# Will this change to a Trainium2 kernel pass its check?

The kernel runs 3 model parts in a row (bertl, mixerl, mpt1b) on the 8 cores of one Trainium2 chip. It is written with Tile and Bass and kept as a source tree under src/, which a build step joins into one file. The check builds it, runs it in the instruction-level simulator with the race detector on, and compares the outputs with a reference. The source before the change passes.

## The change

~~~diff
--- a/src/bertl/ffn.py
+++ b/src/bertl/ffn.py
@@ -1,33 +1,37 @@
 from src.bertl.config import UNIT_TILES
 from src.common.arena import Banks
 from src.common.dims import BF16, KT, P
-from src.common.mlp import Shared
+from src.common.mlp import Joint, Shared
 from src.common.tokens import KEPT, REST
 def receive(k):
-    tiles = [k.arena.sb(f"other_{name}", [P, KT, n], BF16) for name, n in (("kept", KEPT), ("rest", REST))]
-    k.put(other_kept=tiles[0], other_rest=tiles[1])
+    tiles = [k.arena.sb("other_kept", [P, KT, KEPT], BF16), k.arena.sb("both_rest", [P, 2, KT, REST], BF16)]
+    k.put(other_kept=tiles[0], both_rest=tiles[1])
     return tiles
 class Ffn:
-    def __init__(self, k):
-        self.k, self.sets = k, {}
-        self.banks = Banks(k.arena, (2, 3, 4, 5, 6, 7))
+    def __init__(self, k, hT):
+        self.k, self.banks = k, Banks(k.arena, (2, 3, 4, 5, 6, 7))
         self.w_up = [k.stream.take(f"wup{u}.{a}") for u in range(2) for a in range(2)]
-    def share(self, name, hT):
-        k = self.k
-        self.sets[name] = Shared(k, name, hT, k.take(f"other_{name}"), UNIT_TILES)
-        self.sets[name].swap()
-    def up(self, name, which):
-        self.sets[name].up(which, self.w_up, "bup", self.banks)
-    def ups_done(self):
+        self.kept = Shared(k, "kept", hT, k.take("other_kept"), UNIT_TILES)
+        self.kept.swap()
+    def up_kept(self, which):
+        self.kept.up(which, self.w_up, "bup", self.banks)
+    def share_rest(self, rest):
+        self.rest = Joint(self.k, "rest", self.k.take("both_rest"), UNIT_TILES)
+        rest.to_features(self.rest.both[:, 0])
+        self.rest.swap()
+    def down_kept(self):
+        self.w_down = [self.k.stream.take(f"wdown{j}") for j in range(4)]
+        self.kept.down_other(self.w_down, self.banks)
+    def total_kept(self):
+        total = self.kept.down_own(self.w_down, self.banks, "bdown", (0, 1), self.kept.hT)
+        self.kept.add_back(total)
+        return total
+    def up_rest(self):
+        self.rest.up(self.w_up, "bup", self.banks)
         self.k.stream.free(4)
-    def take_down(self):
-        self.w_down = [self.k.stream.take(f"wdown{j}") for j in range(4)]
-    def down_other(self, name, banks=None):
-        self.sets[name].down_other(self.w_down, banks or self.banks)
-    def down_own(self, name, sum_banks, banks=None, act_only=False):
-        part = self.sets[name]
-        part.act_only = act_only
-        return part.down_own(self.w_down, banks or self.banks, "bdown", sum_banks, part.hT)
-    def add_back(self, name, total):
-        self.sets[name].add_back(total)
+    def down_rest_units(self):
+        return self.rest.down_units(self.w_down, "bdown", Banks(self.k.arena, (2, 3, 4, 5)), (6, 7))
+    def send_rest(self):
+        self.rest.send_back()
+        self.k.stream.free(4)
 
--- a/src/bertl/layer.py
+++ b/src/bertl/layer.py
@@ -17,19 +17,15 @@
     parts = proj.begin(k)
     k.consts.make_table(1, 3)
     k.rows.spread(("gm0", "bm0", "gt", "bt"), Banks(k.arena, (0, 1, 2, 3)))
-    k.warm.run(8, 0)
+    k.warm.run(3, 0)
     hT, rest = proj.run(k, attention, parts)
-    ffn = Ffn(k)
-    ffn.share("kept", hT)
-    ffn.up("kept", 0)
-    ffn.share("rest", rest.to_features())
-    ffn.up("kept", 1)
+    ffn = Ffn(k, hT)
+    ffn.up_kept(0)
+    ffn.share_rest(rest)
+    ffn.up_kept(1)
     mixerl_tokens.load(k)
     k.stream.issue(6)
-    ffn.take_down()
-    ffn.down_other("kept")
+    ffn.down_kept()
     mixerl_tokens.prepare(k)
-    total = ffn.down_own("kept", (0, 1))
-    ffn.add_back("kept", total)
-    return *rows(k, "kept", total), ffn
+    return *rows(k, "kept", ffn.total_kept()), ffn
 
--- a/src/bertl/plan.py
+++ b/src/bertl/plan.py
@@ -3,7 +3,6 @@
 from src.common.dims import D, KT
 from src.common.loads import deep_chunks, interleaved, wide_chunks
 from src.common.tokens import BLOCK, KEPT, REST
-SETS = (("kept", KEPT, "b.down"), ("rest", REST, "b.rest"))
 BUFS = [
     *(Buf(f"xs{t}", D * 2, "b.load", "b.load") for t in range(TT)),
     Buf("xT", KT * BLOCK * 2, "b.load", "b.attn"),
@@ -19,15 +18,18 @@
     Buf("x_rest", D * 2, "b.load", "b.proj"),
         Buf("n_kept", D * 2, "b.proj", "b.proj"),
     Buf("n_rest", D * 2, "b.proj", "b.up"),
-    *(Buf(f"hT_{n}", KT * t * 2, "b.proj", last) for n, t, last in SETS),
-    *(Buf(f"other_{n}", KT * t * 2, "b.attn", last) for n, t, last in SETS),
-    *(Buf(f"hid_{n}{i}", UNIT_TILES * t * 2, "b.proj", last) for n, t, last in SETS for i in range(2)),
-    *(Buf(f"back_{n}", KT * t * 2, "b.proj", last) for n, t, last in SETS),
-    *(Buf(f"{f}_{n}", KT * t * 2, "b.down", last) for n, t, last in SETS for f in ("forth", "zT")),
+    *(Buf(f"{n}_kept", KT * KEPT * 2, "b.proj", "b.down") for n in ("hT", "back")),
+    Buf("other_kept", KT * KEPT * 2, "b.attn", "b.down"),
+    *(Buf(f"hid_kept{i}", UNIT_TILES * KEPT * 2, "b.proj", "b.down") for i in range(2)),
+    *(Buf(f"{n}_kept", KT * KEPT * 2, "b.down", "b.down") for n in ("forth", "zT")),
+    Buf("both_rest", 2 * KT * REST * 2, "b.attn", "b.rest"),
+    Buf("hid_rest", 2 * UNIT_TILES * REST * 2, "b.up", "b.rest"),
+    Buf("back_rest", KT * REST * 2, "b.up", "m.up"),
+    *(Buf(f"{n}_rest", KT * REST * 2, "b.late", "m.up") for n in ("forth", "zT")),
     *(Buf(n, D * 2, "b.proj", "m.up") for n in ("gm0", "bm0")),
     Buf("packed_rows", 5 * D * 2, "b.load", "b.proj"),
     Buf("y_kept", D * 2, "b.out", "m.up"),
-    Buf("y_rest", D * 2, "m.join", "m.up"),
+    Buf("y_rest", D * 2, "m.up", "m.down"),
 ]
 def loads(k):
     ins = k.ins
--- a/src/bertl/proj.py
+++ b/src/bertl/proj.py
@@ -26,10 +26,8 @@
         self.n = self.k.arena.sb(f"n_{self.name}", [P, D], BF16)
         self.stats.normalize(self.n[: self.rows, HALVES[0]], self.ps[0][: self.rows])
         self.stats.normalize_act(self.n[: self.rows, HALVES[1]], self.ps[1][: self.rows])
-    def to_features(self):
-        hT = self.k.arena.sb(f"hT_{self.name}", [P, KT, self.rows], BF16)
-        to_features(self.k, hT, self.n, self.rows, self.places, "ga", "ba")
-        return hT
+    def to_features(self, out):
+        to_features(self.k, out, self.n, self.rows, self.places, "ga", "ba")
 def begin(k):
     parts = [Part(k, "kept", (4, 5), (0, 1)), Part(k, "rest", (6, 7), (2, 3))]
     for part in parts:
@@ -42,7 +40,8 @@
     kept.project(mix_kept, w)
     kept.normalize()
     rest.project(mix_rest, w)
-    hT = kept.to_features()
+    hT = k.arena.sb("hT_kept", [P, KT, KEPT], BF16)
+    kept.to_features(hT)
     rest.normalize()
     k.stream.free(2)
     return hT, rest
--- a/src/common/mlp.py
+++ b/src/common/mlp.py
@@ -25,7 +25,7 @@
         self.hid = [k.arena.sb(f"hid_{name}{i}", [P, units, self.tokens], BF16) for i in range(2)]
         self.back = k.arena.sb(f"back_{name}", [P, TILES, self.tokens], BF16)
     def swap(self):
-        self.arrival = self.k.pair.swap(self.other, self.hT, [self.back])
+        self.arrival = self.k.pair.swap((self.other, self.other[:]), (self.hT, self.hT[:]), [self.back])
     def up(self, which, chunks, bias, banks):
         if which:
             self.arrival.wait(self.k.nc.tensor)
@@ -39,7 +39,7 @@
             else:
                 k.nc.vector.tensor_copy(out=part[:, m, :], in_=ps)
         down(k, chunks, self.hid[1], banks, copy)
-        self.arrival = k.pair.swap(self.back, part)
+        self.arrival = k.pair.swap((self.back, self.back[:]), (part, part[:]))
     def down_own(self, chunks, banks, bias, sum_banks, residual=None):
         k = self.k
         out = k.arena.sb(f"zT_{self.name}", [P, TILES, self.tokens], BF16)
@@ -60,4 +60,46 @@
         self.arrival.wait(self.k.nc.tensor)
         for m in range(TILES):
             total.add(self.back, m, last=m % (TILES // 2) == TILES // 2 - 1)
+class Joint:
+    def __init__(self, k, name, both, units):
+        self.k, self.name, self.both = k, name, both
+        self.tokens = both.shape[3]
+        self.hid = k.arena.sb(f"hid_{name}", [P, units, 2, self.tokens], BF16)
+        self.back = k.arena.sb(f"back_{name}", [P, TILES, self.tokens], BF16)
+    def swap(self):
+        self.arrival = self.k.pair.swap((self.both, self.both[:, 1]), (self.both, self.both[:, 0]), [self.back])
+    def up(self, chunks, bias, banks):
+        k = self.k
+        self.arrival.wait(k.nc.tensor)
+        for m in range(self.hid.shape[1]):
+            w, cols = chunks[2 * (m // TILES) : 2 * (m // TILES) + 2], slice(m % TILES * P, (m % TILES + 1) * P)
+            ps = banks.tile([P, 2, self.tokens], F32, "up")
+            accumulate(k, ps[:], [(w[kt // ROWS][:, kt % ROWS, cols], self.both[:, :, kt, :]) for kt in range(2 * ROWS)])
+            k.nc.scalar.activation(out=self.hid[:, m], in_=ps[:], func=ACT.Gelu_apprx_tanh, bias=k.consts.column(bias, m))
+    def down_units(self, chunks, bias, banks, sum_banks):
+        k = self.k
+        self.part = k.arena.sb(f"forth_{self.name}", [P, TILES, self.tokens], BF16)
+        self.out = k.arena.sb(f"zT_{self.name}", [P, TILES, self.tokens], BF16)
+        self.total = TokenSum(k, self.tokens, sum_banks)
+        def unit(m):
+            cols, kts = slice(m * P, (m + 1) * P), range(self.hid.shape[1])
+            ps = banks.tile([P, 2, self.tokens], F32, "dn")
+            for kt in kts:
+                w = chunks[kt // ROWS][:, kt % ROWS, cols]
+                k.nc.tensor.matmul(ps[:], lhsT=w, rhs=self.hid[:, kt], start=kt == 0, stop=False)
+            k.nc.tensor.matmul(ps[:, 0], lhsT=k.consts.ident[:], rhs=self.both[:, 0, m, :], start=False, stop=True)
+            k.nc.scalar.activation(out=self.out[:, m, :], in_=ps[:, 0], func=ACT.Identity, bias=k.consts.column(bias, m))
+            k.nc.scalar.copy(out=self.part[:, m, :], in_=ps[:, 1])
+            if m >= LAG:
+                self.total.add(self.out, m - LAG)
+        return [lambda m=m: unit(m) for m in range(TILES)]
+    def send_back(self):
+        for m in range(TILES - LAG, TILES):
+            self.total.add(self.out, m)
+        self.arrival = self.k.pair.swap((self.back, self.back[:]), (self.part, self.part[:]))
+    def add_back(self):
+        self.arrival.wait(self.k.nc.tensor)
+        for m in range(TILES):
+            self.total.add(self.back, m, last=m % (TILES // 2) == TILES // 2 - 1)
+        return self.total
 
--- a/src/common/pair.py
+++ b/src/common/pair.py
@@ -7,9 +7,10 @@
     def swap(self, out, src, releases=()):
         sends = self.k.sends
         arrived = sends.arrival()
-        with sends.section(ENGINES, [src, out], releases) as pool:
+        tiles = [out[0]] if out[0] is src[0] else [src[0], out[0]]
+        with sends.section(ENGINES, tiles, releases) as pool:
             for arm in pool.switch_core_id(n=ARMS):
                 pid, routing_id, mask = route(arm, rank_of(arm) ^ 1, ENGINES)
-                pool.remote_dma(out[:], src[:], arrived, sends.sem, pid, routing_id, mask)
-        return Arrival(arrived, ENGINES, out)
+                pool.remote_dma(out[1], src[1], arrived, sends.sem, pid, routing_id, mask)
+        return Arrival(arrived, ENGINES, out[0])
 
--- a/src/mixerl/tokens.py
+++ b/src/mixerl/tokens.py
@@ -60,7 +60,7 @@
     k.stream.free()
     wtd = k.take("wtd")
     t_out = k.arena.sb("t_out", [KEPT, CORES, P], BF16)
-    banks = Banks(k.arena, [6, 7])
+    banks = Banks(k.arena, [0, 1])
     for half in range(2):
         ps = banks.tile([KEPT, 4, P], F32, "td")
         for i in range(4):
--- a/src/schedule.py
+++ b/src/schedule.py
@@ -7,7 +7,7 @@
 from src.common.consts import Consts
 from src.common.dims import CHUNK_BYTES
 from src.common.exchange import Exchange
-from src.common.order import ENGINES
+from src.common.order import ENGINES, emit
 from src.common.pair import Pair
 from src.common.rows import Rows
 from src.common.stages import STAGES
@@ -56,29 +56,28 @@
     k.stream.add_late()
     k.stream.issue(3)
     arrival = mixerl_tokens.scatter(k, y)
-    ffn.up("rest", 0)
-    ffn.up("rest", 1)
-    ffn.ups_done()
-    ffn.down_other("rest")
+    ffn.up_rest()
+    units = ffn.down_rest_units()
+    emit(*units[:4])
     arrival = mixerl_tokens.mix(k, arrival)
-    total = ffn.down_own("rest", (6, 7), Banks(k.arena, (2, 3, 4, 5)), act_only=True)
-    ffn.add_back("rest", total)
-    k.warm.run(5, 1)
-    k.stream.free(4)
-    arrival.wait(k.nc.gpsimd)
-    kept_out.send(y, y[:KEPT, :])
+    emit(*units[4:])
+    ffn.send_rest()
+    k.warm.run(12, 1)
     def after_join(join):
         k.stream.issue(after=join)
-        y_rest, rest_out = bertl_rows(k, "rest", total, act=False)
+        kept_out.send(y, y[:KEPT, :])
+    def rest_rows():
+        y_rest, rest_out = bertl_rows(k, "rest", ffn.rest.add_back(), act=False)
         rest_out.send(y_rest, y_rest[:REST, :])
-        kept_out.store()
-        rest_out.store()
+        folded.fold(range(4))
+        outs.append(rest_out)
+    outs = [kept_out]
     folded = Folded(k)
-    fillers = [lambda: folded.fold(range(4)), lambda: folded.fold(range(4, 8))]
-    y1, stats, y1_out = mixerl.channel_mix(k, y, arrival, after_join, fillers)
+    y1, stats, y1_out = mixerl.channel_mix(k, y, arrival, after_join, [rest_rows, lambda: folded.fold(range(4, 8))])
     def after_gather(arrival):
-        arrival.wait(k.nc.gpsimd)
+        arrival.wait(k.nc.gpsimd, k.nc.sync)
         y1_out.send(y1, y1[:, :])
-        y1_out.store()
+        for rows in (*outs, y1_out):
+            rows.store()
     mpt1b.run(k, y1, stats, folded, after_gather)
 
~~~

## Review

The change joins the own and the other rest tokens into one tile, moves PSUM banks in mixerl/tokens.py and moves waits in schedule.py. Which files make up src/?

~~~text
$ wc -l src/*
    1 src/NAME
   72 src/bertl/attention.py
   11 src/bertl/config.py
   32 src/bertl/ffn.py
   34 src/bertl/layer.py
   20 src/bertl/load_x.py
   30 src/bertl/mix.py
   19 src/bertl/out.py
   35 src/bertl/plan.py
   48 src/bertl/proj.py
   45 src/bertl/qkv.py
   43 src/bertl/scores.py
  206 src/build.py
   59 src/common/arena.py
   26 src/common/arrival.py
   49 src/common/consts.py
   15 src/common/cores.py
   14 src/common/dims.py
   21 src/common/exchange.py
   11 src/common/linear.py
   14 src/common/loads.py
   62 src/common/mlp.py
   29 src/common/norm.py
   19 src/common/order.py
   12 src/common/outputs.py
   14 src/common/pair.py
   22 src/common/root.py
   23 src/common/rows.py
   20 src/common/stages.py
   28 src/common/state.py
   54 src/common/stream.py
   15 src/common/tokens.py
   28 src/common/transpose.py
   10 src/common/warm.py
   23 src/main.py
   48 src/mixerl/channels.py
    9 src/mixerl/layer.py
   36 src/mixerl/plan.py
   75 src/mixerl/tokens.py
   27 src/mpt1b/layer.py
   54 src/mpt1b/mlp.py
   39 src/mpt1b/norm.py
   24 src/mpt1b/plan.py
   83 src/schedule.py
 1559 total
~~~

The listing shows 44 files, schedule.py at 83 lines holding the top-level order. In what order do the stages, banks and waits run before the change?

~~~text
$ cat -n src/schedule.py | sed -n '1,80p'
1	from src.bertl import layer as bertl
2	from src.bertl import load_x
3	from src.bertl import plan as bertl_plan
4	from src.bertl.out import rows as bertl_rows
5	from src.common.arena import Banks, Buf, open_arena
6	from src.common.arrival import Sends
7	from src.common.consts import Consts
8	from src.common.dims import CHUNK_BYTES
9	from src.common.exchange import Exchange
10	from src.common.order import ENGINES
11	from src.common.pair import Pair
12	from src.common.rows import Rows
13	from src.common.stages import STAGES
14	from src.common.state import Kernel
15	from src.common.stream import Stream
16	from src.common.tokens import KEPT, REST
17	from src.common.warm import Warm
18	from src.mixerl import layer as mixerl
19	from src.mixerl import plan as mixerl_plan
20	from src.mixerl import tokens as mixerl_tokens
21	from src.mpt1b import layer as mpt1b
22	from src.mpt1b.mlp import Folded
23	from src.mpt1b import plan as mpt1b_plan
24	SLOTS, LATE_SLOTS = 14, 4
25	LATE_FROM = "b.out"
26	ROWS = {"bo": "bertl_b_o", "gm0": "bertl_g_m", "bm0": "bertl_b_m", "gt": "mixerl_g_t0", "bt": "mixerl_b_t0"}
27	def common_bufs():
28	    first, last = STAGES[0], STAGES[-1]
29	    bufs = [Buf(f"ring{i}", CHUNK_BYTES, first, last) for i in range(SLOTS)]
30	    bufs += [Buf(f"ring{SLOTS + i}", CHUNK_BYTES, LATE_FROM, last) for i in range(LATE_SLOTS)]
31	    bufs += [Buf("ident", 256, first, last), Buf("ones", 256, first, last), Buf("zeros", 1024, first, last), Buf("opening", 64, first, last), Buf("col_rows", 512, first, "b.proj"), Buf("minus_half", 4, first, last)]
32	    bufs += [Buf("col_table0", 512, first, last), Buf("col_table1", 512, first, last)]
33	    return bufs
34	def run(tc, ins, outs):
35	    k = Kernel(tc, ins, outs)
36	    bufs = common_bufs() + bertl_plan.BUFS + mixerl_plan.BUFS + mpt1b_plan.BUFS
37	    with open_arena(tc, bufs, STAGES) as arena, tc.tile_pool(name="scratch", bufs=4) as scratch, tc.manual_schedule(engines=ENGINES):
38	        k.arena, k.scratch = arena, scratch
39	        k.sends, k.exchange, k.pair, k.warm = Sends(k), Exchange(k), Pair(k), Warm(k)
40	        k.stream = Stream(k, bertl_plan.loads(k) + mixerl_plan.loads(k) + mpt1b_plan.loads(k), SLOTS, LATE_SLOTS)
41	        loads(k)
42	        layers(k)
43	def loads(k):
44	    k.consts, k.rows = Consts(k), Rows(k, ROWS)
45	    k.consts.load_table(0, k.nc.scalar)
46	    pid = k.nc.sync.partition_id()
47	    load_x.load_block(k, pid)
48	    k.stream.issue(3)
49	    load_x.load_own(k, pid, *k.rows.pieces())
50	    k.stream.issue(2)
51	    k.consts.load_table(1, k.nc.sync)
52	    k.stream.issue(8)
53	    k.stream.hold()
54	def layers(k):
55	    y, kept_out, ffn = bertl.start(k)
56	    k.stream.add_late()
57	    k.stream.issue(3)
58	    arrival = mixerl_tokens.scatter(k, y)
59	    ffn.up("rest", 0)
60	    ffn.up("rest", 1)
61	    ffn.ups_done()
62	    ffn.down_other("rest")
63	    arrival = mixerl_tokens.mix(k, arrival)
64	    total = ffn.down_own("rest", (6, 7), Banks(k.arena, (2, 3, 4, 5)), act_only=True)
65	    ffn.add_back("rest", total)
66	    k.warm.run(5, 1)
67	    k.stream.free(4)
68	    arrival.wait(k.nc.gpsimd)
69	    kept_out.send(y, y[:KEPT, :])
70	    def after_join(join):
71	        k.stream.issue(after=join)
72	        y_rest, rest_out = bertl_rows(k, "rest", total, act=False)
73	        rest_out.send(y_rest, y_rest[:REST, :])
74	        kept_out.store()
75	        rest_out.store()
76	    folded = Folded(k)
77	    fillers = [lambda: folded.fold(range(4)), lambda: folded.fold(range(4, 8))]
78	    y1, stats, y1_out = mixerl.channel_mix(k, y, arrival, after_join, fillers)
79	    def after_gather(arrival):
80	        arrival.wait(k.nc.gpsimd)
~~~

schedule.py lines 54-78 give the order of work up to channel_mix. Where do the MixerL token phase's tiles and PSUM banks get allocated, and what does mix do on each engine?

~~~text
$ cat -n src/mixerl/tokens.py | sed -n '1,75p'
1	from src.common.arena import Banks
2	from src.common.dims import ACT, BF16, CHUNK, CORES, D, F32, P
3	from src.common.linear import accumulate
4	from src.common.norm import RowStats, gain_bias_rows
5	from src.common.stream import load as stream_load
6	from src.common.tokens import KEPT, KEPT_PIECES, rows_of_one
7	from src.mpt1b import norm as mpt1b_norm
8	EPS = 1e-6
9	HT = 4
10	def receive_channels(k):
11	    tile = k.arena.sb("h0A", [KEPT, CORES, P], BF16)
12	    k.put(h0A=tile)
13	    return tile
14	def receive_other(k):
15	    tile = k.arena.sb("h2_other", [P, D // P, KEPT], BF16)
16	    k.put(h2_other=tile)
17	    return tile
18	def load(k):
19	    raw, pid = k.arena.sb("wtd", [P, HT, 768], BF16), k.nc.sync.partition_id()
20	    bias = k.arena.sb("btd", [KEPT, 1], BF16)
21	    column = k.ins["mixerl_b_td0"][:].unsqueeze(1)
22	    pieces = [(bias[first : first + n, :], rows_of_one(column, n, base, pid)) for first, n, base in KEPT_PIECES]
23	    pieces.append((raw[:], k.ins["mixerl_w_td0"].rearrange("(k p) n -> p k n", p=P)))
24	    stream_load(k, k.tc.alloc_semaphore("wtd"), [raw, bias], pieces)
25	    k.put(wtd_raw=raw, btd=bias)
26	def prepare(k):
27	    nc, arena = k.nc, k.arena
28	    raw = k.take("wtd_raw")
29	    own = arena.sb("wtd_own", [P, HT, CORES, KEPT], BF16)
30	    for h in range(HT):
31	        for first, n, base in KEPT_PIECES:
32	            picked = raw[:, h, base : base + CORES * n].rearrange("p (s i) -> p s i", i=n)
33	            nc.gpsimd.tensor_copy(out=own[:, h, :, first : first + n], in_=picked)
34	    k.put(wtd=own)
35	def scatter(k, y):
36	    stats = RowStats(k, KEPT, 2)
37	    stats.add(y[:KEPT])
38	    stats.finish(EPS)
39	    h = k.arena.sb("h0", [KEPT, D], BF16)
40	    gain, bias = k.rows["gt"], k.rows["bt"]
41	    for half in range(2):
42	        cols = slice(half * CHUNK, (half + 1) * CHUNK)
43	        stats.normalize(h[:, cols], y[:KEPT, cols])
44	        gain_bias_rows(k, h[:, cols], h[:, cols], gain[:KEPT, cols], bias[:KEPT, cols])
45	    out, t_in = k.take("h0A"), k.arena.sb("t_in", [KEPT, CORES, P], BF16)
46	    src = (h, h[:].rearrange("p (s c) -> p s c", s=CORES))
47	    arrival = k.exchange.all_to_all((out, out[:]), src, "R p S c -> S p R c", [t_in])
48	    k.put(t_in=t_in)
49	    return arrival
50	def mix(k, arrival):
51	    nc, h = k.nc, arrival.tile
52	    arrival.wait(nc.tensor)
53	    w = k.stream.take("wtu")
54	    gT = k.arena.sb("gT", [P, HT, P], BF16)
55	    banks = Banks(k.arena, [2, 3, 4, 5])
56	    for m in range(HT):
57	        ps = banks.tile([P, P], F32, "tu")
58	        accumulate(k, ps[:], [(w[:, r, m * P : (m + 1) * P], h[:, r, :]) for r in range(CORES)])
59	        nc.scalar.activation(out=gT[:, m, :], in_=ps[:], func=ACT.Gelu_apprx_tanh, bias=k.consts.column("btu", m))
60	    k.stream.free()
61	    wtd = k.take("wtd")
62	    t_out = k.arena.sb("t_out", [KEPT, CORES, P], BF16)
63	    banks = Banks(k.arena, [6, 7])
64	    for half in range(2):
65	        ps = banks.tile([KEPT, 4, P], F32, "td")
66	        for i in range(4):
67	            s = 4 * half + i
68	            accumulate(k, ps[:, i, :], [(wtd[:, m, s, :], gT[:, m, :]) for m in range(HT)])
69	        if half:
70	            nc.scalar.copy(out=t_out[:, 4:, :], in_=ps[:])
71	        else:
72	            nc.vector.tensor_copy(out=t_out[:, :4, :], in_=ps[:])
73	    t_in = k.take("t_in")
74	    releases = [mpt1b_norm.receive_tokens(k), receive_other(k)]
75	    return k.exchange.all_to_all((t_in, t_in[:]), (t_out, t_out[:]), "R p S c -> S p R c", releases)
~~~

The change passes rest_rows as the first filler of channel_mix and gives after_join a different body. When does channel_mix call each filler, and on which banks?

~~~text
$ cat -n src/mixerl/channels.py | sed -n '1,48p'
1	from src.common.arena import Banks
2	from src.common.dims import ALU, BF16, CHUNK, D, F32, KT, P
3	from src.common.mlp import Shared
4	from src.common.norm import RowStats
5	from src.common.tokens import KEPT
6	from src.common.transpose import to_features
7	from src.mixerl.tokens import EPS
8	def join(k, y, arrival):
9	    nc = k.nc
10	    x2 = k.arena.sb("x2", [KEPT, D], F32)
11	    stats = RowStats(k, KEPT, 2)
12	    arrival.wait(nc.vector)
13	    t, bias = arrival.tile[:].rearrange("p r c -> p (r c)"), k.take("btd")
14	    for half in range(2):
15	        cols = slice(half * CHUNK, (half + 1) * CHUNK)
16	        add = nc.vector.scalar_tensor_tensor(out=x2[:, cols], in0=t[:, cols], scalar=bias[:], in1=y[:KEPT, cols], op0=ALU.add, op1=ALU.add)
17	        stats.add(x2[:, cols])
18	    stats.finish(EPS, shift=True)
19	    n = k.arena.sb("n2", [KEPT, D], BF16)
20	    stats.normalize(n[:, :CHUNK], x2[:, :CHUNK])
21	    stats.normalize_act(n[:, CHUNK:], x2[:, CHUNK:])
22	    hT = k.arena.sb("h2T", [P, KT, KEPT], BF16)
23	    to_features(k, hT, n, KEPT, (0, 1), "gc", "bc")
24	    shared = Shared(k, "mixer", hT, k.take("h2_other"), 16, act_only=True)
25	    shared.swap()
26	    return x2, shared, add
27	def mlp(k, x2, shared, fillers):
28	    nc = k.nc
29	    banks = Banks(k.arena, (2, 3, 4, 5, 6, 7))
30	    w = [k.stream.take(f"cup{u}.{a}") for u in range(2) for a in range(2)]
31	    shared.up(0, w, "cup", Banks(k.arena, (2, 3, 4, 5)))
32	    fillers[0]()
33	    shared.up(1, w, "cup", banks)
34	    fillers[1]()
35	    k.stream.free(4)
36	    w = [k.stream.take(f"cdown{j}") for j in range(4)]
37	    shared.down_other(w, banks)
38	    total = shared.down_own(w, banks, "cdown", (0, 1))
39	    shared.add_back(total)
40	    k.warm.run(9, 2)
41	    k.stream.free(4)
42	    y1 = k.arena.sb("y1", [KEPT, D], BF16)
43	    stats = RowStats(k, KEPT, 2)
44	    for h in range(2):
45	        cols = slice(h * CHUNK, (h + 1) * CHUNK)
46	        nc.vector.tensor_tensor(out=y1[:, cols], in0=x2[:, cols], in1=total.half(h), op=ALU.add)
47	        stats.add(y1[:, cols])
48	    return y1, stats
~~~

The change adds class Joint to mlp.py and reuses TokenSum and LAG from it. What do Shared and down do before the change?

~~~text
$ cat -n src/common/mlp.py | sed -n '1,62p'
1	from src.common.dims import ACT, BF16, F32, P
2	from src.common.linear import accumulate
3	from src.common.loads import ROWS
4	from src.common.transpose import TokenSum
5	TILES = 8
6	LAG = 2
7	def up(k, chunks, hT, hid, bias, banks):
8	    kts = range(2 * ROWS)
9	    for m in range(hid.shape[1]):
10	        w, cols = chunks[2 * (m // TILES) : 2 * (m // TILES) + 2], slice(m % TILES * P, (m % TILES + 1) * P)
11	        ps = banks.tile([P, hid.shape[2]], F32, "up")
12	        accumulate(k, ps[:], [(w[kt // ROWS][:, kt % ROWS, cols], hT[:, kt, :]) for kt in kts])
13	        k.nc.scalar.activation(out=hid[:, m, :], in_=ps[:], func=ACT.Gelu_apprx_tanh, bias=k.consts.column(bias, m))
14	def down(k, chunks, hid, banks, evacuate, residual=None):
15	    for m in range(TILES):
16	        cols = slice(m * P, (m + 1) * P)
17	        ps = banks.tile([P, hid.shape[2]], F32, "dn")
18	        pairs = [(k.consts.ident[:], residual[:, m, :])] if residual is not None else []
19	        accumulate(k, ps[:], pairs + [(chunks[kt // ROWS][:, kt % ROWS, cols], hid[:, kt, :]) for kt in range(hid.shape[1])])
20	        evacuate(m, ps[:])
21	class Shared:
22	    def __init__(self, k, name, hT, other, units, act_only=False):
23	        self.k, self.name, self.hT, self.other, self.act_only = k, name, hT, other, act_only
24	        self.tokens = hT.shape[2]
25	        self.hid = [k.arena.sb(f"hid_{name}{i}", [P, units, self.tokens], BF16) for i in range(2)]
26	        self.back = k.arena.sb(f"back_{name}", [P, TILES, self.tokens], BF16)
27	    def swap(self):
28	        self.arrival = self.k.pair.swap(self.other, self.hT, [self.back])
29	    def up(self, which, chunks, bias, banks):
30	        if which:
31	            self.arrival.wait(self.k.nc.tensor)
32	        up(self.k, chunks, (self.hT, self.other)[which], self.hid[which], bias, banks)
33	    def down_other(self, chunks, banks):
34	        k = self.k
35	        part = k.arena.sb(f"forth_{self.name}", [P, TILES, self.tokens], BF16)
36	        def copy(m, ps):
37	            if m % 2 or self.act_only:
38	                k.nc.scalar.copy(out=part[:, m, :], in_=ps)
39	            else:
40	                k.nc.vector.tensor_copy(out=part[:, m, :], in_=ps)
41	        down(k, chunks, self.hid[1], banks, copy)
42	        self.arrival = k.pair.swap(self.back, part)
43	    def down_own(self, chunks, banks, bias, sum_banks, residual=None):
44	        k = self.k
45	        out = k.arena.sb(f"zT_{self.name}", [P, TILES, self.tokens], BF16)
46	        total = TokenSum(k, self.tokens, sum_banks)
47	        def add_bias(m, ps):
48	            b = k.consts.column(bias, m)
49	            if m % 2 or self.act_only:
50	                k.nc.scalar.activation(out=out[:, m, :], in_=ps, func=ACT.Identity, bias=b)
51	            else:
52	                k.nc.vector.tensor_scalar_add(out[:, m, :], ps, b)
53	            if m >= LAG:
54	                total.add(out, m - LAG)
55	        down(k, chunks, self.hid[0], banks, add_bias, residual)
56	        for m in range(TILES - LAG, TILES):
57	            total.add(out, m)
58	        return total
59	    def add_back(self, total):
60	        self.arrival.wait(self.k.nc.tensor)
61	        for m in range(TILES):
62	            total.add(self.back, m, last=m % (TILES // 2) == TILES // 2 - 1)
~~~

Pair.swap in the change takes pairs of a tile and a slice, and builds the section's tile list from them. How do Sends.section, its releases and the arrival semaphores work?

~~~text
$ cat -n src/common/arrival.py | sed -n '1,26p'
1	class Sends:
2	    def __init__(self, k):
3	        self.k, self.sem, self.count = k, k.tc.alloc_semaphore("sent"), 0
4	    def arrival(self):
5	        self.count += 1
6	        return self.k.tc.alloc_semaphore(f"arrived{self.count}", fresh=True)
7	    def section(self, increments, tiles, releases=()):
8	        return Send(self.k, self.sem, increments, tiles, releases)
9	class Send:
10	    def __init__(self, k, sem, increments, tiles, releases):
11	        self.k, self.releases = k, releases
12	        self.critical = k.tc.tile_critical(done={(sem, increments): [*tiles, *releases]})
13	    def __enter__(self):
14	        self.critical.__enter__()
15	        pool = self.k.nc.gpsimd
16	        if self.releases:
17	            pool.clobber_nop([pool.lower_ap(t[:]) for t in self.releases])
18	        return pool
19	    def __exit__(self, *exc):
20	        return self.critical.__exit__(*exc)
21	class Arrival:
22	    def __init__(self, sem, count, tile):
23	        self.sem, self.count, self.tile = sem, count, tile
24	    def wait(self, *engines):
25	        for engine in engines:
26	            engine.wait_ge(self.sem, engine.to_reg(self.count), synchronizes=[engine.lower_ap(self.tile[:])])
~~~

mlp.py 7-62, tokens.py 50-75 and channels.py 27-48 show the bank use. Hazards: bank clashes with held 6 and 7 or new 0 and 1, ps[:, 1] closing without stop, ring slot order, both_rest halves. Which slot does stream.free release?

~~~text
$ cat -n src/common/stream.py | sed -n '1,54p'
1	from collections import deque
2	from dataclasses import dataclass
3	from concourse import mybir
4	from src.common.dims import BF16
5	DMA_INC = 16
6	WAIT = mybir.DependencyInfo(mybir.DependencyClass.Sync, mybir.DependencyReason.DATA)
7	@dataclass(frozen=True)
8	class Load:
9	    name: str
10	    shape: tuple
11	    pieces: tuple
12	def load(k, sem, tiles, pieces, engine=None, after=None):
13	    engine = engine or k.nc.sync
14	    with k.tc.tile_critical(done={(sem, DMA_INC * len(pieces)): tiles}) as section:
15	        for out, source in pieces:
16	            engine.dma_start(out=out, in_=source).then_inc(sem, DMA_INC)
17	    if after is not None:
18	        k.tc.add_manual_dep(section, after.ins.name, WAIT)
19	class Stream:
20	    def __init__(self, k, loads, slots, late):
21	        self.k, self.loads = k, list(loads)
22	        self.sems = [k.tc.alloc_semaphore(f"slot{i}") for i in range(slots + late)]
23	        self.free_slots, self.late = deque(range(slots)), range(slots, slots + late)
24	        self.used, self.tiles = deque(), {}
25	        self.issued = self.taken = 0
26	        self.held, self.gate = False, None
27	    def issue(self, count=99, after=None):
28	        self.gate = after
29	        while count and self.free_slots and self.issued < len(self.loads):
30	            one, slot = self.loads[self.issued], self.free_slots.popleft()
31	            tile = self.k.arena.sb(f"ring{slot}", one.shape, BF16)
32	            load(self.k, self.sems[slot], [tile], [(tile[where], source) for where, source in one.pieces], after=self.gate)
33	            self.tiles[self.issued], self.gate = tile, None
34	            self.used.append(slot)
35	            self.issued += 1
36	            count -= 1
37	    def take(self, name):
38	        assert self.loads[self.taken].name == name, (self.loads[self.taken].name, name)
39	        tile = self.tiles[self.taken]
40	        self.taken += 1
41	        return tile
42	    def ahead(self, name):
43	        return next(self.tiles[i] for i in range(self.taken, self.issued) if self.loads[i].name == name)
44	    def free(self, count=1):
45	        for _ in range(count):
46	            self.free_slots.append(self.used.popleft())
47	        if not self.held:
48	            self.issue()
49	    def add_late(self):
50	        self.free_slots.extend(self.late)
51	        if not self.held:
52	            self.issue()
53	    def hold(self):
54	        self.held = True
~~~

TokenSum and to_features come from transpose.py. How do they use start, stop, banks, and does to_features accept a view such as both[:, 0]?

~~~text
$ cat -n src/common/transpose.py | sed -n '1,28p'
1	from src.common.dims import ACT, ALU, BF16, CHUNK, F32, KT, P
2	def transpose_tiles(k, out, src, rows, tiles, interleaved=False):
3	    ident = k.consts.ident
4	    for i, t in enumerate(tiles):
5	        tile = src[:rows, t::KT] if interleaved else src[:rows, t * P : (t + 1) * P]
6	        k.nc.tensor.transpose(out[:, i, :rows], tile, ident[:rows, :rows])
7	def to_features(k, out, src, rows, banks, gain, bias):
8	    ps = [k.arena.ps(b, [P, KT // 2, rows], BF16, "tr") for b in banks]
9	    half = KT // 2
10	    for i in range(2):
11	        transpose_tiles(k, ps[i], src, rows, range(i * half, (i + 1) * half))
12	    for t in range(half):
13	        g, b = k.consts.column(gain, t), k.consts.column(bias, t)
14	        k.nc.vector.tensor_scalar(out=out[:, t, :], in0=ps[0][:, t, :], scalar1=g, scalar2=b, op0=ALU.mult, op1=ALU.add)
15	        g, b = k.consts.column(gain, half + t), k.consts.column(bias, half + t)
16	        k.nc.scalar.activation(out=out[:, half + t, :], in_=ps[1][:, t, :], func=ACT.Identity, scale=g, bias=b)
17	class TokenSum:
18	    def __init__(self, k, rows, banks):
19	        self.k, self.rows = k, rows
20	        self.ps = [k.arena.ps(b, [P, CHUNK], F32, "sum") for b in banks]
21	        self.fresh = [True, True]
22	    def add(self, src, m, last=False):
23	        half, at = divmod(m, KT // 2)
24	        first, self.fresh[half] = self.fresh[half], False
25	        out = self.ps[half][: self.rows, at * P : (at + 1) * P]
26	        self.k.nc.tensor.matmul(out, lhsT=src[:, m, : self.rows], rhs=self.k.consts.ident[:], start=first, stop=last, skip_group_check=True)
27	    def half(self, h):
28	        return self.ps[h][: self.rows]
~~~

The output rows helper consumes the TokenSum. What does bertl/out.py read and write on which engine?

~~~text
$ grep -rnE . src/bertl/out.py
1:from src.bertl.config import EPS
2:from src.common.dims import BF16, CHUNK, D, P
3:from src.common.norm import RowStats, gain_bias_rows
4:from src.common.outputs import RowsOut
5:from src.common.tokens import KEPT, KEPT_PIECES, REST, REST_PIECES
6:def rows(k, name, total, act=True):
7:    count, pieces = {"kept": (KEPT, KEPT_PIECES), "rest": (REST, REST_PIECES)}[name]
8:    stats = RowStats(k, count, 2)
9:    for h in range(2):
10:        stats.add(total.half(h))
11:    stats.finish(EPS, shift=act)
12:    y = k.arena.sb(f"y_{name}", [P, D], BF16)
13:    halves = [slice(h * CHUNK, (h + 1) * CHUNK) for h in range(2)]
14:    stats.normalize(y[:count, halves[0]], total.half(0))
15:    (stats.normalize_act if act else stats.normalize)(y[:count, halves[1]], total.half(1))
16:    gain, bias = k.rows["gm0"], k.rows["bm0"]
17:    for cols in halves:
18:        gain_bias_rows(k, y[:count, cols], y[:count, cols], gain[:count, cols], bias[:count, cols])
19:    return y, RowsOut(k, f"y0_{name}", count, D, k.outs[0], pieces)
~~~

The fillers are called in mixerl/channels.py, lines 32 and 34; after_join is not called there. In which order does channel_mix call them?

~~~text
$ grep -rnE . src/mixerl/layer.py
1:from src.common.dims import D
2:from src.common.outputs import RowsOut
3:from src.common.tokens import KEPT, KEPT_PIECES
4:from src.mixerl import channels, tokens
5:def channel_mix(k, y, arrival, after_join, fillers):
6:    x2, shared, first = channels.join(k, y, arrival)
7:    after_join(first)
8:    y1, stats = channels.mlp(k, x2, shared, fillers)
9:    return y1, stats, RowsOut(k, "y1", KEPT, D, k.outs[1], KEPT_PIECES)
~~~

Stream lines 44-48 free the oldest slots, and the change keeps that sequence. Bank 6 and 7 holders are the rest sum until rest_rows, then channels.py line 33. Does KEPT resolve in proj.py, and who calls receive?

~~~text
$ grep -rnE 'import .*(KEPT|KT|BF16|REST)|receive\(|other_rest|hT_rest|other_kept|pair\.swap|hid_rest|rest\.to_features|releases|sends\.section' src
src/mpt1b/norm.py:2:from src.common.dims import ALU, BF16, CHUNK, CORES, D, KT, P
src/mpt1b/norm.py:3:from src.common.tokens import KEPT, ODD_PIECES, ODDS
src/mpt1b/layer.py:2:from src.common.dims import BF16, CHUNK, CORES, P
src/mpt1b/mlp.py:2:from src.common.dims import ACT, ALU, BF16, CHUNK, CORES, D, F32, KT, P
src/mpt1b/plan.py:2:from src.common.dims import CHUNK, CORES, D, KT
src/bertl/proj.py:2:from src.common.dims import BF16, CHUNK, D, F32, KT, P
src/bertl/proj.py:5:from src.common.tokens import KEPT, REST
src/bertl/mix.py:2:from src.common.dims import ALU, BF16, CORES, F32, P
src/bertl/layer.py:25:    ffn.share("rest", rest.to_features())
src/bertl/load_x.py:3:from src.common.dims import BF16, D, P
src/bertl/load_x.py:5:from src.common.tokens import BLOCK, KEPT, KEPT_PIECES, REST, REST_PIECES, rows_of_one
src/bertl/plan.py:3:from src.common.dims import D, KT
src/bertl/plan.py:5:from src.common.tokens import BLOCK, KEPT, REST
src/bertl/attention.py:7:from src.common.dims import BF16, CORES, KT, P
src/bertl/attention.py:9:from src.common.tokens import BLOCK, KEPT, REST, RUN
src/bertl/attention.py:61:        releases = [mixerl_tokens.receive_channels(k), *ffn.receive(k)]
src/bertl/attention.py:63:        self.arrival = k.exchange.all_to_all((self.own, self.own[:]), (mixT, mixT[:]), "R p k S c -> S p R k c", releases)
src/bertl/ffn.py:3:from src.common.dims import BF16, KT, P
src/bertl/ffn.py:5:from src.common.tokens import KEPT, REST
src/bertl/ffn.py:6:def receive(k):
src/bertl/ffn.py:8:    k.put(other_kept=tiles[0], other_rest=tiles[1])
src/bertl/scores.py:3:from src.common.dims import ACT, ALU, BF16, F32, P
src/bertl/qkv.py:2:from src.common.dims import ACT, ALU, BF16, F32, KT, P
src/bertl/out.py:2:from src.common.dims import BF16, CHUNK, D, P
src/bertl/out.py:5:from src.common.tokens import KEPT, KEPT_PIECES, REST, REST_PIECES
src/schedule.py:16:from src.common.tokens import KEPT, REST
src/common/arrival.py:7:    def section(self, increments, tiles, releases=()):
src/common/arrival.py:8:        return Send(self.k, self.sem, increments, tiles, releases)
src/common/arrival.py:10:    def __init__(self, k, sem, increments, tiles, releases):
src/common/arrival.py:11:        self.k, self.releases = k, releases
src/common/arrival.py:12:        self.critical = k.tc.tile_critical(done={(sem, increments): [*tiles, *releases]})
src/common/arrival.py:16:        if self.releases:
src/common/arrival.py:17:            pool.clobber_nop([pool.lower_ap(t[:]) for t in self.releases])
src/common/transpose.py:1:from src.common.dims import ACT, ALU, BF16, CHUNK, F32, KT, P
src/common/warm.py:1:from src.common.dims import BF16, CHUNK, F32, P
src/common/outputs.py:1:from src.common.dims import BF16, CORES
src/common/stream.py:4:from src.common.dims import BF16
src/common/mlp.py:1:from src.common.dims import ACT, BF16, F32, P
src/common/mlp.py:28:        self.arrival = self.k.pair.swap(self.other, self.hT, [self.back])
src/common/mlp.py:42:        self.arrival = k.pair.swap(self.back, part)
(61 lines in all)
~~~

No line read showed the grain of the group check, and so that hazard is weighed as open. Some of the other hazards close on lines of mlp.py, channels.py and stream.py. Does the changed kernel pass the check?

## Verdict

1. The rest tokens use one tile, both_rest. The partner writes half 1, local code writes half 0. The attention exchange releases the whole tile (attention.py 61-63), and Joint.up waits on PE for the arrival before it reads both halves.
2. back_rest is released in the first swap. The partner's return follows its wait for that swap. Both sides keep this order.
3. Banks: the rest sum holds 6 and 7 until rest_rows. The mix moves td to 0 and 1, where the kept sum was already read by rows. channels.py 31 uses 2 to 5 before the filler; line 33 takes 6 and 7 after it.
4. Ring: the frees remain 4, 1, 4 before issue(after=join), and after hold() neither free nor add_late issues a load by itself, so the SP wait for the gather stands behind the loads.
5. The Pool wait before kept_out.send is gone. The mixer swap sends h2T, which depends on the vector wait in join (channels.py 12), so it still follows the mix arrival.
6. Most weight: ps[:, 1] gets no stop while ps[:, 0] does. The arithmetic is right; the group check's grain is unread and open. It likely accepts this.

Forecast: passes.

## The check

~~~text
tile_stack_bertl_mixerl_mpt1b.py: 42 modules, 1439 lines
Relative error of output 0 in the simulator: 4.709e-03
Relative error of output 1 in the simulator: 5.954e-03
Relative error of output 2 in the simulator: 6.782e-03
1 passed
~~~

## What the pass rests on

The check passed, so the open ps[:, 1] hazard did not fire. The choice on which safety rests most is the td bank pair 0 and 1. What do the docs say happens when a tile is opened on bytes whose earlier tile is used later?

~~~text
$ grep -rnE 'waiting for tile slot|offset=|released? (after|when|at|once)|last use|deadlock' docs/trainium-docs/programming-models/02-tile.md
(library or docs, not printed)
~~~

02-tile.md line 48 says that the first write of a tile placed by offset waits for the last use of tiles written earlier on its bytes. This patch moves the td banks back to 6 and 7, where the open rest sum lies. Does the kernel then hang at the build?

The td tiles of mix lie in banks 0 and 1 because the rest TokenSum already holds bank 6, written by units 2 and 3 before mix, and is used until rest_rows. With td in 6 and 7, the first td write waits for the last use of the sum in bank 6. That use is a read of the finished sum in rest_rows, which needs the later adds, and these stand behind the td matmuls in PE's manual order. The tile slot and PE's order then wait on each other, so Tile's scheduler should find a deadlock.

~~~diff
--- a/src/mixerl/tokens.py
+++ b/src/mixerl/tokens.py
@@ -60,7 +60,7 @@
     k.stream.free()
     wtd = k.take("wtd")
     t_out = k.arena.sb("t_out", [KEPT, CORES, P], BF16)
-    banks = Banks(k.arena, [0, 1])
+    banks = Banks(k.arena, [6, 7])
     for half in range(2):
         ps = banks.tile([KEPT, 4, P], F32, "td")
         for i in range(4):
~~~

Likely a deadlock at the build: the scheduler should report a td tile, td6, waiting for a slot that sum6 holds, while later PE instructions that use sum6 are queued behind it; the simulator should never start.

~~~text
tile_stack_bertl_mixerl_mpt1b.py: 42 modules, 1439 lines
E   concourse.bass_interp.DeadlockException: Deadlock detected!
E   Tile td6_5130 (needed by I-5131, InstMatmult from src/common/linear.py:5) is waiting for a slot of tag 'offset=12288 bytes=2048 bufs=1 align_bytes=32' of pool 'banks' (bufs=1); all of that tag's slots are held by sum6_5001.
E   If the tiles on a line above must be live at the same time, raise bufs= for their tag or give some of them another tag.
E   If tiles on the same bytes must be live at the same time, give one of them other bytes, for example with offset= or a larger ring window.
Core 0 deadlocked waiting for tile slot td6_5130 (space=PSUM, bytes=262144, tag=Some("offset=12288 bytes=2048 bufs=1 align_bytes=32_banks_98")) in I-5131
(cores stuck: [0]; every core's waits and its program are in check.log)
1 failed
~~~

## Why

In the changed kernel, Joint.down_units in src/common/mlp.py opens the rest TokenSum in banks 6 and 7, and units 2 and 3 add to bank 6 before mix; the td tiles of src/mixerl/tokens.py lie in banks 0 and 1, and this version passed. With only td put back in 6 and 7, Tile's scheduler found a deadlock at the build: td6 waited for the slot held by sum6, whose later adds are written behind mix. The runs do not isolate the both_rest halves, the moved waits or the missing stop on ps[:, 1].

The td tiles and the rest sum shared banks 6 and 7 and passed where the sum was opened after mix, passed in separate banks where it was opened before mix, and deadlocked in shared banks where it was opened before mix.

Read before the verdict: src/schedule.py:1-80, src/mixerl/tokens.py:1-75, src/mixerl/channels.py:1-48, src/common/mlp.py:1-62, src/common/arrival.py:1-26, src/common/stream.py:1-54, src/common/transpose.py:1-28.
